# Will this change to a Trainium2 kernel pass its check?

The kernel runs 3 model parts in a row (pythia410, gru, glmedge) on the 8 cores of one Trainium2 chip. It is written with Tile and Bass and kept as a source tree under src/, which a build step joins into one file. The check builds it, runs it in the instruction-level simulator with the race detector on, and compares the outputs with a reference. The source before the change passes.

## The change

~~~diff
--- a/src/common/norms.py
+++ b/src/common/norms.py
@@ -1,15 +1,13 @@
 from src.common.matmul import accumulate
 from src.common.types import ALU, F32, I32, P
 MAGIC = 1597463007.0
-def row_stats(core, name, tiles, eps):
-    n, half = len(tiles), tiles[0].shape[1] // 2
-    stats = core.tile(f"{name}_stats", (n, 2, 6), F32, bufs=2)
-    both = core.tile(f"{name}_both", (n, 2), F32, bufs=2)
-    for t, rows in enumerate(tiles):
-        for h in range(2):
-            core.dve.bn_stats(out=stats[:, t, h, :], in_=rows[:, h * half:(h + 1) * half])
-        core.dve.bn_aggr(out=both[:, t, :], in_=stats[:, t])
-    return both, [rsqrt(core, name, both[:, t, 1:2], eps) for t in range(n)]
+def row_stats(core, name, rows, eps):
+    half = rows.shape[1] // 2
+    stats, both = core.tile(f"{name}_stats", (2, 6), F32, bufs=2), core.tile(f"{name}_both", (2,), F32, bufs=2)
+    for h in range(2):
+        core.dve.bn_stats(out=stats[:, h, :], in_=rows[:, h * half:(h + 1) * half])
+    core.dve.bn_aggr(out=both[:], in_=stats[:])
+    return both[:, 0:1], rsqrt(core, name, both[:, 1:2], eps)
 def row_scale(core, out, rows, mean, scale):
     core.dve.tensor_scalar(out=out, in0=rows, scalar1=mean, scalar2=scale, op0=ALU.subtract, op1=ALU.mult)
 def rsqrt(core, name, var, eps):
@@ -20,7 +18,7 @@
     dve.tensor_scalar(out=half, in0=v, scalar1=-0.5, scalar2=None, op0=ALU.mult)
     dve.tensor_scalar(out=guess.bitcast(I32), in0=v.bitcast(I32), scalar1=-0.5, scalar2=MAGIC, op0=ALU.mult, op1=ALU.add)
     now = guess
-    for _ in range(4):
+    for _ in range(3):
         dve.tensor_scalar(out=part, in0=now, scalar1=now, scalar2=half, op0=ALU.mult, op1=ALU.mult)
         dve.tensor_scalar(out=y, in0=part, scalar1=1.5, scalar2=now, op0=ALU.add, op1=ALU.mult)
         now = y
--- a/src/pythia/combine.py
+++ b/src/pythia/combine.py
@@ -1,3 +1,4 @@
+from src.common.matmul import accumulate
 from src.common.transpose import flip
 from src.common.types import ALU, F32
 from src.pythia import config as c
@@ -10,9 +11,13 @@
     core, plan = me.core, me.plan
     me.y = me.tile("y", c.GROUP, bufs=3)
     sum_ = me.tile("sum", c.GROUP, dtype=F32)
-    core.dve.tensor_tensor(out=sum_[:], in0=me.got[:, 0], in1=me.got[:, 1], op=ALU.add)
-    for r in range(2, 8):
-        core.dve.tensor_tensor(out=sum_[:], in0=sum_[:], in1=me.got[:, r], op=ALU.add)
+    if me.g == c.GROUPS - 1:
+        sum_ = core.banks.mm(c.GROUP)
+        accumulate(core, sum_[:], [(core.consts.ident, me.got[:, r]) for r in range(8)])
+    else:
+        core.dve.tensor_tensor(out=sum_[:], in0=me.got[:, 0], in1=me.got[:, 1], op=ALU.add)
+        for r in range(2, 8):
+            core.dve.tensor_tensor(out=sum_[:], in0=sum_[:], in1=me.got[:, r], op=ALU.add)
     core.dve.scalar_tensor_tensor(out=me.y[:], in0=sum_[:], scalar=plan.out_bias[:, 0:1],
                                   in1=plan.x_mine[:, me.tokens], op0=ALU.add, op1=ALU.add)
 def hand_over(me):
--- a/src/pythia/norm.py
+++ b/src/pythia/norm.py
@@ -18,11 +18,10 @@
         x = self.core.ins["pythia410_x"].rearrange("(g r i) d -> g (r i) d", g=c.GROUPS, r=CORES)
         parts = [(self.x[2], self.x[2][(g - 1) * PART:g * PART], x[g, bass.ds(rank * PART, PART), :]) for g in range(1, c.GROUPS)]
         return self.core.load("py_x_mine", self.core.sp, parts)
-    def stats(self, tiles):
-        self.ln = row_stats(self.core, "py_ln", [self.x[t][:] for t in tiles], c.EPS)
-    def rows(self, t, place):
-        both, scale = self.ln
-        row_scale(self.core, self.x[t][:], self.x[t][:], both[:, place, 0:1], scale[place])
+    def stats(self, t):
+        self.mean, self.scale = row_stats(self.core, "py_ln", self.x[t][:], c.EPS)
+    def rows(self, t):
+        row_scale(self.core, self.x[t][:], self.x[t][:], self.mean, self.scale)
     def _turn(self, t):
         blocks = self.x[t][:].rearrange("t (h p l) -> t h l p", h=2, l=4)
         bank = self.core.banks.flip(c.K_BLOCKS, 128)
--- a/src/pythia/streams.py
+++ b/src/pythia/streams.py
@@ -5,19 +5,16 @@
     for me in groups:
         for name in ("flat", "asked", "max", "hidden", "turned", "weighed", "mixed", "out", "shares", "total", "x", "sent"):
             setattr(me, f"at_{name}", Event())
+        me.at_half = [me.at_flat, me.at_flat] if me.g else [Event(), me.at_flat]
 def norms(norm, groups, at_mine, places):
-    yield Piece("dve 5.2", needs=[norm.at_first])
-    norm.stats((0, 1))
-    for t in range(2):
+    for t, loaded in enumerate([norm.at_first, norm.at_first, at_mine]):
+        yield Piece("dve 2.4", needs=[loaded])
+        norm.stats(t)
         yield Piece("dve .55")
-        norm.rows(t, t)
-    for t in range(2):
-        yield Piece("pe .7 act 1.0", bank="flip", gives=[groups[0].at_flat] if t else (), free=not t)
-        norm.turn_first(t)
-    yield Piece("dve 2.6", needs=[at_mine])
-    norm.stats((2,))
-    yield Piece("dve .55")
-    norm.rows(2, 0)
+        norm.rows(t)
+        if t < 2:
+            yield Piece("pe .7 act 1.0", bank="flip", gives=[groups[0].at_half[t]], free=True)
+            norm.turn_first(t)
     yield Piece("pe .7 act 1.1", bank="flip")
     norm.turn_mine()
     parts = [Event() for _ in places]
@@ -30,7 +27,7 @@
 def feed(groups, at_qkv, at_rope):
     for me in groups:
         for t in range(2):
-            yield Piece("pe 1.6 dve .65", needs=[at_qkv, me.at_flat], bank="mm", free=not t)
+            yield Piece("pe 1.6 dve .65", needs=[*at_qkv, me.at_half[t]], bank="mm", free=not t)
             qkv.rows(me, t)
         yield Piece("dve .6", needs=[at_rope])
         rope.turn(me)
@@ -82,7 +79,7 @@
         combine.send(me, two_back)
 def sums(groups, at_residual):
     for me in groups:
-        yield me.piece("dve 3.4", needs=[me.at_shares, at_residual, *([groups[me.g - 3].at_sent] if me.g > 2 else [])], gives=[me.at_total])
+        yield me.piece("dve 3.4" if me.g < 4 else "pe 1.1 dve .5", needs=[me.at_shares, at_residual, *([groups[me.g - 3].at_sent] if me.g > 2 else [])], gives=[me.at_total])
         combine.total(me)
         if me.g < 4:
             yield me.piece("dve .2 pool .1", gives=[me.at_x], lag=ODD)
--- a/src/pythia/weights.py
+++ b/src/pythia/weights.py
@@ -30,7 +30,11 @@
         core.dve.tensor_copy(out=tile[:], in_=bank[:].rearrange("p l (i h) -> p h l i", h=2))
     return [tile[:].rearrange("p h l i -> p (h l) i") for tile in out]
 def scale_qkv(core, plan, gains, k):
-    core.dve.tensor_scalar(out=plan.qkv[:, :, k, :], in0=plan.qkv_raw[:, :, k, :], scalar1=gains[:, k, 0:1], scalar2=None, op0=ALU.mult)
+    out, raw, gain = plan.qkv[:, :, k, :], plan.qkv_raw[:, :, k, :], gains[:, k, 0:1]
+    if k % 3 == 2:
+        core.act.mul(out=out, in_=raw, mul=gain)
+    else:
+        core.dve.tensor_scalar(out=out, in0=raw, scalar1=gain, scalar2=None, op0=ALU.mult)
 def qkv_bias(core, plan, biases, rows):
     wide = core.tile("py_wide", (c.K_BLOCKS, 128))
     core.act.copy(out=wide[:], in_=biases[:, :, 1:2].to_broadcast((P, c.K_BLOCKS, 128)))
--- a/src/schedule.py
+++ b/src/schedule.py
@@ -35,7 +35,7 @@
         core.arena.span("glm_values", 24 * 512)
         self.gru = Gru(core, GruPlan(core), self.groups)
         self.glm = Glm(core, GlmPlan(core))
-        for name in ("gains", "qkv", "up", "rope", "residual", "cols", "gates", "mlp", "glm"):
+        for name in ("gains", "scaled", "qkv", "up", "rope", "residual", "cols", "gates", "mlp", "glm"):
             setattr(self, f"at_{name}", Event())
     def places(self):
         gru, glm = self.gru.plan, self.glm.plan
@@ -55,7 +55,7 @@
             "sums": streams.sums(groups, self.at_residual),
             "attention": streams.attention(groups, out_bank),
             "maxima": streams.maxima(groups),
-            "feed": streams.feed(groups, self.at_qkv, self.at_rope),
+            "feed": streams.feed(groups, (self.at_qkv, self.at_scaled), self.at_rope),
             "out": streams.out(groups, self.at_down, gru.at_driven),
             "up": streams.up(groups, self.at_up),
             "qkv weights": self.qkv_weights(),
@@ -98,7 +98,7 @@
         yield Piece("pe .3 dve .3", needs=[self.at_vec], bank="flip", gives=[self.at_gains])
         self.gains, self.biases = py_weights.turn_vec(core, self.vec)
         for k in range(py_config.K_BLOCKS):
-            yield Piece("dve .27", needs=[self.at_qkv_raw], free=True)
+            yield Piece("act .5" if k % 3 == 2 else "dve .27", needs=[self.at_qkv_raw], free=True, gives=[self.at_scaled] if k == 7 else ())
             py_weights.scale_qkv(core, py, self.gains, k)
         yield Piece("act 1.0 pe 1.6 act .5", bank="mm", gives=[self.at_qkv])
         py_weights.qkv_bias(core, py, self.biases, self.rows)
~~~

## Review

The diff makes combine.total put the last group's sum into a PSUM bank through accumulate, while the old code summed in SBUF on the DVE. What are the shape and dtype of me.got, who fills it, and which lines read me.y after total in src/pythia/combine.py?

~~~text
$ cat -n src/pythia/combine.py | sed -n '1,60p'
1	from src.common.transpose import flip
2	from src.common.types import ALU, F32
3	from src.pythia import config as c
4	def send(me, two_back):
5	    me.got = me.plan.got[me.g % 2]
6	    if two_back:
7	        me.core.exchange.hold(two_back.x_next)
8	    me.core.exchange.scatter(me.got[:], me.share[:])
9	def total(me):
10	    core, plan = me.core, me.plan
11	    me.y = me.tile("y", c.GROUP, bufs=3)
12	    sum_ = me.tile("sum", c.GROUP, dtype=F32)
13	    core.dve.tensor_tensor(out=sum_[:], in0=me.got[:, 0], in1=me.got[:, 1], op=ALU.add)
14	    for r in range(2, 8):
15	        core.dve.tensor_tensor(out=sum_[:], in0=sum_[:], in1=me.got[:, r], op=ALU.add)
16	    core.dve.scalar_tensor_tensor(out=me.y[:], in0=sum_[:], scalar=plan.out_bias[:, 0:1],
17	                                  in1=plan.x_mine[:, me.tokens], op0=ALU.add, op1=ALU.add)
18	def hand_over(me):
19	    me.odd = me.tile("odd", 128, bufs=4)
20	    me.x_next = me.plan.x_next[:, me.g % 2]
21	    me.core.dve.tensor_copy(out=me.odd[:], in_=me.y[:, 1::2])
22	    me.core.exchange.gather(me.x_next, me.odd[:])
23	def emit(me):
24	    core = me.core
25	    rows = me.tile("rows", 2, 128)
26	    bank = core.banks.flip(2, 128)
27	    flip(core, [(bank[:, t, :], me.y[:, t * 128:t * 128 + 128]) for t in range(2)])
28	    core.act.copy(out=rows[:], in_=bank[:])
29	    core.collected[0].send(me.tokens.start, c.GROUP, rows, lambda out, rank: out[:, rank * 128:rank * 128 + 128].rearrange("(t p) m -> p t m", t=2))
30	def store(me):
31	    me.core.collected[0].store(me.tokens.start, c.GROUP)
~~~

In src/pythia/combine.py send fills me.got, a plan tile picked by me.g % 2, through core.exchange.scatter (lines 5-8); emit and hand_over read me.y; got's shape was not shown. Hazard one: remote arrivals in got now read by PE rather than DVE may lack a wait. Which lines of src/common/exchange.py wait for the arrivals, on which engine, and what marks the tile written?

~~~text
$ cat -n src/common/exchange.py | sed -n '1,60p'
1	from contextlib import contextmanager
2	from src.common.types import CORES
3	EVERYONE = [list(range(CORES))]
4	class Exchange:
5	    def __init__(self, core, link):
6	        self.core, self.link, self.used = core, link, 0
7	    def gather(self, dst, src, pattern="R p f -> S p R f"):
8	        self._send(dst, src, repeat=pattern)
9	    def scatter(self, dst, src, pattern="R p S f -> S p R f"):
10	        self._send(dst, src, rearrange=pattern)
11	    def _send(self, dst, src, **pattern):
12	        arrived = self.link.sems[self.used]
13	        self.used += 1
14	        total = self.link.remote_dma_broadcast_einops(dst, src, remote_sem=arrived, **pattern)
15	        self.link.wait_inc(arrived, total, acquire=[dst])
16	    def hold(self, place):
17	        self.core.pool.keepalive_nop([self.core.pool.lower_ap(place)])
18	@contextmanager
19	def opened(core, places, count):
20	    with core.tc.collective(replica_groups=EVERYONE, shared_outs=[tile[:] for tile in places], sems=count) as link:
21	        core.exchange = Exchange(core, link)
22	        yield
23	        assert core.exchange.used == count, (core.exchange.used, count)
~~~

src/common/exchange.py line 15 answers it in part: wait_inc acquires dst on the arrival semaphore, without naming an engine; line 17 makes Pool hold a place before a scatter. The diff retimes pieces and events in src/pythia/streams.py. Which events order feed, norms, send and sums there, and can feed run before qkv weights or x_t for t 1 are emitted?

~~~text
$ cat -n src/pythia/streams.py | sed -n '1,80p'
1	from src.common.weave import Event, Piece
2	from src.pythia import attend, combine, config as c, mlp, qkv, rope, rowmax
3	FLAT, SHARES, ODD, FIRST = 6.0, 9.5, 5.5, 6.0
4	def events(groups):
5	    for me in groups:
6	        for name in ("flat", "asked", "max", "hidden", "turned", "weighed", "mixed", "out", "shares", "total", "x", "sent"):
7	            setattr(me, f"at_{name}", Event())
8	def norms(norm, groups, at_mine, places):
9	    yield Piece("dve 5.2", needs=[norm.at_first])
10	    norm.stats((0, 1))
11	    for t in range(2):
12	        yield Piece("dve .55")
13	        norm.rows(t, t)
14	    for t in range(2):
15	        yield Piece("pe .7 act 1.0", bank="flip", gives=[groups[0].at_flat] if t else (), free=not t)
16	        norm.turn_first(t)
17	    yield Piece("dve 2.6", needs=[at_mine])
18	    norm.stats((2,))
19	    yield Piece("dve .55")
20	    norm.rows(2, 0)
21	    yield Piece("pe .7 act 1.1", bank="flip")
22	    norm.turn_mine()
23	    parts = [Event() for _ in places]
24	    for me, place, there in zip(groups[1:], places, parts):
25	        yield Piece("pool .1", gives=[there], lag=FLAT + 1.5 * me.g)
26	        norm.gather(me.g, place)
27	    for me, there in zip(groups[1:], parts):
28	        yield Piece("dve 1.0", needs=[there], gives=[me.at_flat])
29	        norm.join(me.g)
30	def feed(groups, at_qkv, at_rope):
31	    for me in groups:
32	        for t in range(2):
33	            yield Piece("pe 1.6 dve .65", needs=[at_qkv, me.at_flat], bank="mm", free=not t)
34	            qkv.rows(me, t)
35	        yield Piece("dve .6", needs=[at_rope])
36	        rope.turn(me)
37	        yield Piece("pe .45 dve .9", needs=[groups[me.g - 2].at_mixed] if me.g > 1 else (), bank="flip", gives=[me.at_asked])
38	        qkv.turn(me)
39	def up(groups, at_up):
40	    for me in groups:
41	        needs = [me.at_flat, at_up] + ([groups[me.g - 1].at_weighed] if me.g else []) + ([groups[me.g - 2].at_out] if me.g > 1 else [])
42	        for f in range(c.FF_BLOCKS):
43	            last = f == c.FF_BLOCKS - 1
44	            yield me.piece("pe 1.1 act .5" if f else "pe 1.1 act 1.8", needs=needs, bank="mm", free=True, gives=[me.at_hidden] if last else ())
45	            mlp.up(me, f)
46	def maxima(groups):
47	    for me in groups:
48	        for t, part, h in rowmax.parts(me):
49	            keys = min(rowmax.PART, rowmax.n_keys(me, t) - part * rowmax.PART) / rowmax.PART
50	            yield me.piece(f"pe {.08 + .27 * keys} dve {.12 + .5 * keys}", needs=[me.at_asked], bank="attn", free=True)
51	            rowmax.part(me, t, part, h)
52	        yield me.piece("dve .1 pe .3 dve .35", bank="flip", gives=[me.at_max])
53	        rowmax.rows(me)
54	def attention(groups, out_bank):
55	    for me in groups:
56	        weighed, blocks = {}, range(0, 2 * me.g + 2, 2)
57	        for r in blocks:
58	            weighed[r] = Event()
59	            for h in range(c.MY_HEADS):
60	                first = r == 0 and h == 0
61	                yield me.piece("pe .5 act 1.9" if first else "pe .5 act .6", needs=[me.at_max, me.at_hidden], bank="attn", free=True,
62	                            gives=([weighed[r]] + [me.at_weighed] * (r == blocks[-1])) if h else ())
63	                attend.weigh(me, r, h)
64	            if r:
65	                yield me.piece("pe .3", needs=[weighed[r - 2]], free=True, hold=out_bank if r == 2 else None)
66	                attend.mix(me, r - 2)
67	        yield me.piece("pe .3 dve .55", needs=[weighed[blocks[-1]]], hold=None if me.g else out_bank, drop=out_bank)
68	        attend.mix(me, blocks[-1])
69	        attend.divide(me)
70	        yield me.piece("pe .15 act .4", bank="flip", gives=[me.at_mixed])
71	        attend.turn(me)
72	def out(groups, at_down, at_driven):
73	    for me in groups:
74	        for b in range(0, 8, 2):
75	            last = b == 6
76	            used = [at_driven[me.g - 2]] if last and me.g > 1 else []
77	            yield me.piece("pe 1.36 dve .7" if b % 4 else "pe 1.36 act .6", needs=[me.at_mixed, me.at_hidden, at_down, *used], bank="mm", free=not last,
78	                        gives=[me.at_out] if last else ())
79	            mlp.out(me, b)
80	        two_back = groups[me.g - 2] if me.g > 1 else None
~~~

Streams lines 14-16 release at_flat after turn_first for t 1, and feed lines 31-34 waited on it before qkv.rows; with the change t 0 waits on at_half[0] and the events in at_qkv; send and sums lie after line 80. Hazard two: qkv.rows may read a half not yet turned. Which columns does each turn_first write, into which tile, in src/pythia/norm.py?

~~~text
$ cat -n src/pythia/norm.py | sed -n '1,60p'
1	import concourse.bass as bass
2	from src.common.norms import row_scale, row_stats
3	from src.common.transpose import flip
4	from src.common.types import CORES
5	from src.pythia import config as c
6	PART = c.GROUP // CORES
7	class Norm:
8	    def __init__(self, core, groups):
9	        self.core, self.groups = core, groups
10	        self.x = [core.tile("py_x", (c.DIM,), bufs=3) for _ in range(3)]
11	        for me in groups:
12	            me.flat = me.tile(f"flat{me.g}", c.K_BLOCKS, c.GROUP)
13	        self.mine = core.tile("py_parts", (c.GROUPS - 1, c.K_BLOCKS, PART))
14	    def fetch_first(self):
15	        x = self.core.ins["pythia410_x"]
16	        return self.core.load("py_x", self.core.sp, [(self.x[t], self.x[t][:], x[t * 128:t * 128 + 128, :]) for t in range(2)])
17	    def fetch_mine(self, rank):
18	        x = self.core.ins["pythia410_x"].rearrange("(g r i) d -> g (r i) d", g=c.GROUPS, r=CORES)
19	        parts = [(self.x[2], self.x[2][(g - 1) * PART:g * PART], x[g, bass.ds(rank * PART, PART), :]) for g in range(1, c.GROUPS)]
20	        return self.core.load("py_x_mine", self.core.sp, parts)
21	    def stats(self, tiles):
22	        self.ln = row_stats(self.core, "py_ln", [self.x[t][:] for t in tiles], c.EPS)
23	    def rows(self, t, place):
24	        both, scale = self.ln
25	        row_scale(self.core, self.x[t][:], self.x[t][:], both[:, place, 0:1], scale[place])
26	    def _turn(self, t):
27	        blocks = self.x[t][:].rearrange("t (h p l) -> t h l p", h=2, l=4)
28	        bank = self.core.banks.flip(c.K_BLOCKS, 128)
29	        flip(self.core, [(bank[:, k, :], blocks[:, k // 4, k % 4, :]) for k in range(c.K_BLOCKS)])
30	        return bank
31	    def turn_first(self, t):
32	        self.core.act.copy(out=self.groups[0].flat[:, :, t * 128:t * 128 + 128], in_=self._turn(t)[:])
33	    def turn_mine(self):
34	        self.core.act.copy(out=self.mine[:], in_=self._turn(2)[:].rearrange("p k (g i) -> p g k i", i=PART))
35	    def gather(self, g, place):
36	        self.groups[g].parts = place.rearrange("p (r k i) -> p r k i", r=CORES, i=PART)
37	        self.core.exchange.gather(self.groups[g].parts, self.mine[:, g - 1], "R p k i -> S p R k i")
38	    def join(self, g):
39	        me = self.groups[g]
40	        self.core.dve.tensor_copy(out=me.flat[:].rearrange("p k (r i) -> p r k i", i=PART), in_=me.parts)
~~~

Norm line 32 answers it: turn_first(t) writes columns t*128 to t*128+128 of groups[0].flat on ACT, and line 40 writes the flat of later groups on DVE. Hazard three: scale_qkv for k 2 and 5 now writes plan.qkv on ACT. Which columns of flat and which part of plan.qkv does qkv.rows, the call in feed line 34, read for one t, in src/pythia/qkv.py?

~~~text
$ cat -n src/pythia/qkv.py | sed -n '1,50p'
1	from src.common.matmul import accumulate
2	from src.common.transpose import flip
3	from src.common.types import ALU
4	from src.pythia import config as c
5	def rows(me, t):
6	    core, plan = me.core, me.plan
7	    if t == 0:
8	        me.qk = me.tile("qk", 2, 4, c.HEAD, bufs=2)
9	    bank = core.banks.mm(3, 128)
10	    accumulate(core, bank[:], [(me.block(k)[:, t * 128:t * 128 + 128], plan.qkv[:, :, k, :]) for k in range(c.K_BLOCKS)])
11	    flat = bank[:].rearrange("p i m -> p (i m)")
12	    core.dve.tensor_tensor(out=me.qk[:, t].rearrange("p h e -> p (h e)"), in0=flat[:, :256], in1=plan.qkv_bias[:, :256], op=ALU.add)
13	    core.dve.tensor_tensor(out=plan.values[:, 2 * me.g + t, :, :c.HEAD], in0=flat[:, 256:].rearrange("p (h e) -> p h e", h=c.MY_HEADS),
14	                           in1=plan.qkv_bias[:, 256:].rearrange("p (h e) -> p h e", h=c.MY_HEADS), op=ALU.add)
15	def turn(me):
16	    core, heads = me.core, me.plan.heads
17	    me.queries = heads.queries[me.g % 2]
18	    bank = core.banks.flip(2, 2, 128)
19	    flip(core, [(bank[:, i, t, :], me.qk[:, t, 2 * i:2 * i + 2, :].rearrange("p h e -> p (h e)")) for i in range(2) for t in range(2)])
20	    for h in range(c.MY_HEADS):
21	        rows = slice(h * 64, h * 64 + 64)
22	        core.dve.tensor_copy(out=me.queries[:c.HEAD, h, :], in_=bank[rows, 0].rearrange("p t m -> p (t m)"))
23	        core.dve.tensor_copy(out=heads.keys[:c.HEAD, h, me.tokens], in_=bank[rows, 1].rearrange("p t m -> p (t m)"))
~~~

Src/pythia/qkv.py line 10 answers it: rows(me, t) reads only the t*128 columns of each block and, for each k, plan.qkv[:, :, k, :], so part k 2 or 5 from ACT is read by PE. Hazards four to six: stale callers of row_stats or stats, the dtype of ident beside got, and the mm bank of the last sum. Where over src are these defined and used?

~~~text
$ grep -rnE 'row_stats|rsqrt\(|def (mm|accumulate|flip|attn|block|piece|tile)\b|ident\b|GROUPS? *=|K_BLOCKS *=|\bgot\b|x_next *=|at_qkv\b|class Piece|at_total|scale_qkv' src
src/gru/mlp.py:40:    core.pe.transpose(out=bank[:], in_=y[:], identity=core.consts.ident)
src/gru/plan.py:5:        def tile(name, *dims, **how):
src/pythia/streams.py:30:def feed(groups, at_qkv, at_rope):
src/pythia/streams.py:33:            yield Piece("pe 1.6 dve .65", needs=[at_qkv, me.at_flat], bank="mm", free=not t)
src/pythia/streams.py:85:        yield me.piece("dve 3.4", needs=[me.at_shares, at_residual, *([groups[me.g - 3].at_sent] if me.g > 2 else [])], gives=[me.at_total])
src/pythia/streams.py:93:        yield me.piece("pe .15 act .4 pool .2", needs=[me.at_total], bank="flip", gives=[arrived, me.at_sent], lag=FIRST)
src/pythia/norm.py:2:from src.common.norms import row_scale, row_stats
src/pythia/norm.py:22:        self.ln = row_stats(self.core, "py_ln", [self.x[t][:] for t in tiles], c.EPS)
src/pythia/config.py:3:GROUP = 256
src/pythia/config.py:4:GROUPS = TOKENS // GROUP
src/pythia/config.py:6:K_BLOCKS = DIM // 128
src/pythia/rowmax.py:21:        accumulate(core, bank[:, split - first:last - first], [(q, keys[:, h, split:last]), (consts.ident, consts.keys_after)])
src/pythia/rowmax.py:32:            core.pe.transpose(out=bank[0:1, h, t * 128:t * 128 + 128], in_=neg[:, t, h:h + 1], identity=core.consts.ident)
src/pythia/plan.py:7:        def tile(name, *dims, **how):
src/pythia/plan.py:21:        self.got = [tile(f"got{i}", 8, c.GROUP) for i in range(2)]
src/pythia/plan.py:22:        self.x_next = tile("x_next", 2, 8, 128)
src/pythia/plan.py:30:    def block(self, k):
src/pythia/plan.py:32:    def tile(self, name, *dims, **how):
src/pythia/plan.py:34:    def piece(self, ops, **how):
src/pythia/weights.py:32:def scale_qkv(core, plan, gains, k):
src/pythia/attend.py:17:            accumulate(core, bank[:, i, cols], [(consts.ident, consts.before_keys), (keys[:, h, block * 128:block * 128 + 128], me.queries[:, h, cols])])
src/pythia/combine.py:5:    me.got = me.plan.got[me.g % 2]
src/pythia/combine.py:8:    me.core.exchange.scatter(me.got[:], me.share[:])
src/pythia/combine.py:13:    core.dve.tensor_tensor(out=sum_[:], in0=me.got[:, 0], in1=me.got[:, 1], op=ALU.add)
src/pythia/combine.py:15:        core.dve.tensor_tensor(out=sum_[:], in0=sum_[:], in1=me.got[:, r], op=ALU.add)
src/pythia/combine.py:20:    me.x_next = me.plan.x_next[:, me.g % 2]
src/schedule.py:42:        return [*self.py.got, self.py.x_next, *gru.trail[1:], gru.every, *gru.all_hid, glm.every, glm.mix]
src/schedule.py:58:            "feed": streams.feed(groups, self.at_qkv, self.at_rope),
src/schedule.py:102:            py_weights.scale_qkv(core, py, self.gains, k)
src/schedule.py:103:        yield Piece("act 1.0 pe 1.6 act .5", bank="mm", gives=[self.at_qkv])
src/common/transpose.py:1:def flip(core, blocks):
src/common/transpose.py:4:        core.pe.transpose(out=out, in_=src, identity=core.consts.ident[:n, :n])
src/common/arena.py:24:    def tile(self, name, dims, dtype=BF16, bufs=1, over=None, within=None, rows=P, room=0):
src/common/banks.py:8:    def mm(self, *dims):
src/common/banks.py:10:    def flip(self, *dims):
src/common/weave.py:10:class Piece:
src/common/consts.py:6:        names = ("ident", "ones", "mean", "keys_after", "before_keys")
src/common/consts.py:11:        self._line(nc, self.ident, ALU.is_equal, 0.0, 1.0)
src/common/matmul.py:1:def accumulate(core, out, pairs, first=True, last=True, resume=False):
src/common/norms.py:4:def row_stats(core, name, tiles, eps):
(47 lines in all)
~~~

The listing was cut at 40 of 47 lines, so further callers of row_stats stay open. src/common/arena.py line 24 gives BF16 and bufs 1 as tile defaults, and src/pythia/plan.py lines 21-22 give got and x_next. The last group allocates sum and then leaves it unwritten, while py_ln_stats shrinks. How does src/common/arena.py place tiles, and when does a slot become free?

~~~text
$ cat -n src/common/arena.py | sed -n '1,70p'
1	from math import prod
2	from src.common.types import BF16, F32, I32, P
3	SIZE = {BF16: 2, F32: 4, I32: 4}
4	GRAIN = 32
5	class Arena:
6	    def __init__(self, pool, limit=212_000):
7	        self.pool, self.limit, self.end = pool, limit, 0
8	        self.spans = {}
9	        self.taken = {}
10	    def span(self, name, size, over=None, within=None):
11	        size = -(-size // GRAIN) * GRAIN
12	        if within:
13	            start, room = self.spans[within]
14	            first = start + self.taken.get(within, 0)
15	            self.taken[within] = first + size - start
16	            assert self.taken[within] <= room, (name, within)
17	        elif over is None:
18	            first, self.end = self.end, self.end + size
19	            assert self.end <= self.limit, (name, self.end)
20	        else:
21	            first = over if isinstance(over, int) else self.spans[over][0]
22	        self.spans[name] = (first, size)
23	        return first
24	    def tile(self, name, dims, dtype=BF16, bufs=1, over=None, within=None, rows=P, room=0):
25	        each = -(-max(room, prod(dims)) * SIZE[dtype] // GRAIN) * GRAIN
26	        if name not in self.spans:
27	            self.span(name, each * bufs, over, within)
28	        first, size = self.spans[name]
29	        assert each * bufs <= size, (name, each, bufs, size)
30	        return self.pool.tile([rows, *dims], dtype, name=name, tag=name, bufs=bufs, offset=first)
31	    def after(self, name):
32	        first, size = self.spans[name]
33	        return first + size
~~~

In src/common/arena.py a tile name gets one span, placed fresh, within another, or over another (lines 12-21), so two names can share bytes by over; when a slot becomes free was not shown. Hazard seven: feed starting early may allocate over bytes norm still uses. Which tiles of src/pythia/plan.py lie over others, and which dtype have got and the outputs of block, tile and piece?

~~~text
$ cat -n src/pythia/plan.py | sed -n '1,60p'
1	from src.common.types import F32
2	from src.common.weave import Piece
3	from src.pythia import config as c
4	from src.pythia.heads import Heads
5	class Plan:
6	    def __init__(self, core):
7	        def tile(name, *dims, **how):
8	            return core.tile(f"py_{name}", dims, **how)
9	        self.qkv_raw = tile("qkv_raw", 3, c.K_BLOCKS, 128)
10	        self.up_raw = tile("up_raw", c.K_BLOCKS, c.MY_FF)
11	        self.qkv = tile("qkv", 3, c.K_BLOCKS, 128)
12	        self.up = tile("up", c.K_BLOCKS, c.MY_FF)
13	        self.down = tile("down", c.FF_BLOCKS, c.DIM)
14	        self.o = tile("o", c.DIM)
15	        self.qkv_bias = tile("qkv_bias", 384, dtype=F32)
16	        self.up_bias = tile("up_bias", c.FF_BLOCKS, dtype=F32)
17	        self.out_bias = tile("out_bias", 1, dtype=F32)
18	        self.cos, self.sin = tile("cos", c.TILES, c.ROT), tile("sin", c.TILES, c.ROT)
19	        self.x_mine = tile("x_mine", c.TOKENS)
20	        self.heads = Heads(core)
21	        self.got = [tile(f"got{i}", 8, c.GROUP) for i in range(2)]
22	        self.x_next = tile("x_next", 2, 8, 128)
23	        self.values = tile("values", c.TILES, c.MY_HEADS, c.HEAD + 1)
24	class Group:
25	    def __init__(self, core, plan, g):
26	        self.core, self.plan, self.g = core, plan, g
27	        self.tokens = slice(g * c.GROUP, (g + 1) * c.GROUP)
28	        self.last_block = 2 * g + 1
29	        self.weights = {}
30	    def block(self, k):
31	        return self.flat[:, k, :]
32	    def tile(self, name, *dims, **how):
33	        return self.core.tile(f"py_{name}", dims, **how)
34	    def piece(self, ops, **how):
35	        return Piece(ops, lead=c.LAST_LEAD if self.g == c.GROUPS - 1 else 0.0, **how)
~~~

Src/pythia/plan.py answers it: lines 9-23 name no over, got is BF16 by default, block is flat[:, k, :], and piece adds only a lead. Hazard seven is still open beyond the plan. Src/schedule.py line 42 lists got and x_next among shared places. Which places receive norm.gather, and what stands in qkv_weights beside the new act pieces, the gains and the qkv_bias piece?

~~~text
$ cat -n src/schedule.py | sed -n '18,97p'
18	    "steps": 0.16, "sums": 0.93, "qkv weights": 3.84, "up weights": 1.76, "gru weights": 0.18, "attention": 0.6, "maxima": 0.54,
19	    "out": 0.5, "feed": 0.46, "up": 0.26, "norms": 0.55, "rope angles": -0.03, "late loads": -1.32, "batch0": 0.5,
20	    "glm": 0.03, "rows": 0.08, "keys": -0.19, "batch1": 0.43, "batch2": 0.14, "batch3": 0.2, "batch4": -0.09,
21	}
22	def run(tc, ins, outs):
23	    with tc.sbuf_pool(name="arena", bufs=1) as sbuf, tc.psum_pool(name="banks", bufs=1) as psum:
24	        with tc.manual_schedule():
25	            program = Program(Core(tc, ins, outs, sbuf, psum))
26	            with opened(program.core, program.places(), EXCHANGES):
27	                program.run()
28	class Program:
29	    def __init__(self, core):
30	        self.core = core
31	        self.py = PythiaPlan(core)
32	        self.groups = [Group(core, self.py, g) for g in range(py_config.GROUPS)]
33	        streams.events(self.groups)
34	        self.norm = Norm(core, self.groups)
35	        core.arena.span("glm_values", 24 * 512)
36	        self.gru = Gru(core, GruPlan(core), self.groups)
37	        self.glm = Glm(core, GlmPlan(core))
38	        for name in ("gains", "qkv", "up", "rope", "residual", "cols", "gates", "mlp", "glm"):
39	            setattr(self, f"at_{name}", Event())
40	    def places(self):
41	        gru, glm = self.gru.plan, self.glm.plan
42	        return [*self.py.got, self.py.x_next, *gru.trail[1:], gru.every, *gru.all_hid, glm.every, glm.mix]
43	    def early_places(self):
44	        x_next, every = (tile[:].rearrange("p a r t -> p (a r t)") for tile in (self.py.x_next, self.gru.plan.every))
45	        return [*(tile[:].rearrange("p r i t -> p (r i t)") for tile in self.gru.plan.all_hid), every, x_next]
46	    def run(self):
47	        self.begin()
48	        groups, gru, glm = self.groups, self.gru, self.glm
49	        last = groups[-1]
50	        weave, out_bank = Weave(BANKS), Lock()
51	        weave.fill = self.warm.fill
52	        weave.clock.update(pe=BEGIN, act=ACT_BEGIN)
53	        self.streams = {
54	            "steps": gru.steps(),
55	            "sums": streams.sums(groups, self.at_residual),
56	            "attention": streams.attention(groups, out_bank),
57	            "maxima": streams.maxima(groups),
58	            "feed": streams.feed(groups, self.at_qkv, self.at_rope),
59	            "out": streams.out(groups, self.at_down, gru.at_driven),
60	            "up": streams.up(groups, self.at_up),
61	            "qkv weights": self.qkv_weights(),
62	            "up weights": self.up_weights(),
63	            "rope angles": self.rope_angles(),
64	            "late loads": self.late_loads(weave),
65	            "gru weights": self.gru_weights(),
66	            "norms": streams.norms(self.norm, groups, self.at_mine, self.early_places()),
67	            "glm": glm.main(gru.at_down[0], lambda: gru.y_first, groups[-2].at_hidden, last.at_asked, last.at_hidden, self.rank, out_bank),
68	            "rows": streams.rows(groups),
69	            "keys": glm.turn_keys(self.at_up),
70	            **{f"batch{b}": gru.batch(b) for b in range(len(BATCHES))},
71	        }
72	        for name, stream in self.streams.items():
73	            weave.add(name, stream, LEADS[name])
74	        weave.run()
75	    def begin(self):
76	        core, py = self.core, self.py
77	        self.warm = Warm(core)
78	        self.warm.fill(BEGIN)
79	        self.norm.at_first = self.norm.fetch_first()
80	        self.rank = core.rank(core.sp)
81	        self.at_mine = self.norm.fetch_mine(self.rank)
82	        self.vec, self.rows, self.at_vec, self.at_qkv_raw, self.angles, self.at_angles = py_weights.fetch_first(core, py)
83	        self.at_up_raw = py_weights.fetch_up(core, py)
84	        self.at_down = py_weights.fetch_out(core, py)
85	    def late_loads(self, weave):
86	        core, gru = self.core, self.gru.plan
87	        yield Piece("sp 1.0", needs=[self.groups[-1].at_flat])
88	        core.sp.keepalive_nop([core.sp.lower_ap(self.groups[-1].flat[:])])
89	        now = {"now": weave.clock["sp"]}
90	        self.x_cols, _ = py_weights.fetch_my_columns(core, self.rank, event=self.at_cols, **now)
91	        yield Piece("sp 8.0")
92	        self.h0, _ = gru_weights.fetch_gates(core, gru, self.rank, event=self.at_gates, **now)
93	        yield Piece("sp 4.0")
94	        self.gru_vec, _ = gru_weights.fetch_mlp(core, gru, event=self.at_mlp, **now)
95	        self.glm_vec, self.angles_glm, _ = glm_weights.fetch_constants(core, event=self.at_glm, **now)
96	    def qkv_weights(self):
97	        core, py = self.core, self.py
~~~

Src/schedule.py lines 43-45 give the norm.gather places as all_hid, every and x_next; qkv_weights runs beyond line 97, so its act pieces are not in this listing. Hazard eight: join(4) reads x_next while peers may hand_over group 0. Hazards four and six stay open. Which complete lists of row_stats callers, banks.mm users and core.act.mul uses does src hold, and where are BANKS and psum used?

~~~text
$ grep -rnE 'row_stats|banks\.mm|\bBANKS\b|psum|\.mul\(|norm\.stats|norm\.rows|self\.free|\.free\b|mul=' src
src/gru/mlp.py:7:    bank = core.banks.mm(wide[2])
src/gru/mlp.py:21:        bank = core.banks.mm(rows)
src/gru/mlp.py:31:    bank = core.banks.mm(rows)
src/gru/project.py:6:    bank = core.banks.mm(n, c.SEQS)
src/gru/weights.py:42:    bank = core.banks.mm(512)
src/pythia/streams.py:10:    norm.stats((0, 1))
src/pythia/streams.py:13:        norm.rows(t, t)
src/pythia/streams.py:18:    norm.stats((2,))
src/pythia/streams.py:20:    norm.rows(2, 0)
src/pythia/norm.py:2:from src.common.norms import row_scale, row_stats
src/pythia/norm.py:22:        self.ln = row_stats(self.core, "py_ln", [self.x[t][:] for t in tiles], c.EPS)
src/pythia/mlp.py:8:    bank = core.banks.mm(c.GROUP)
src/pythia/mlp.py:15:    bank = core.banks.mm(2, c.GROUP)
src/pythia/weights.py:37:    bank = core.banks.mm(3, 128)
src/pythia/weights.py:50:    core.act.mul(out=plan.up[:, k, :], in_=plan.up_raw[:, k, :], mul=gains[:, k, 2:3])
src/pythia/weights.py:53:    bank = core.banks.mm(512)
src/pythia/qkv.py:9:    bank = core.banks.mm(3, 128)
src/schedule.py:1:from src.common.banks import BANKS
src/schedule.py:23:    with tc.sbuf_pool(name="arena", bufs=1) as sbuf, tc.psum_pool(name="banks", bufs=1) as psum:
src/schedule.py:25:            program = Program(Core(tc, ins, outs, sbuf, psum))
src/schedule.py:50:        weave, out_bank = Weave(BANKS), Lock()
src/common/core.py:10:    def __init__(self, tc, ins, outs, sbuf, psum):
src/common/core.py:16:        self.arena, self.banks = Arena(sbuf), Banks(psum)
src/common/banks.py:2:BANKS = {"mm": 2, "attn": 2, "out": 1, "step": 1, "flip": 1, "warm": 1}
src/common/banks.py:7:        return self.pool.tile(shape, dtype, name=name or use, tag=use, bufs=BANKS[use])
src/common/weave.py:14:        self.needs, self.gives, self.lag, self.bank, self.free = needs, gives, lag, bank, free
src/common/weave.py:62:        s[3] = first_end if piece.free else t
src/common/norms.py:4:def row_stats(core, name, tiles, eps):
src/common/norms.py:30:    bank = core.banks.mm(P)
src/common/norms.py:38:    bank = core.banks.mm(P)
src/glmedge/project.py:11:    bank = core.banks.mm(2, c.SEQS)
src/glmedge/weights.py:29:    bank = core.banks.mm(512)
src/glmedge/qkv.py:9:    bank = core.banks.mm(5, c.MINE)
src/glmedge/qkv.py:14:    bank = core.banks.mm(128)
~~~

The complete list has norm.py line 22 as the single row_stats call and streams as the stats callers, both rewritten; weights.py line 50 already does core.act.mul with a gains column; pythia/mlp.py line 8 takes the same mm(c.GROUP); BANKS gives mm two slots. Hazard nine: the last sums piece names no bank. How does src/common/weave.py treat bank, free, needs and gives when it chooses the emission order?

~~~text
$ cat -n src/common/weave.py | sed -n '1,75p'
1	HOP = 0.12
2	ENGINES = ("pe", "act", "dve", "pool", "sp")
3	AGE = 0.04
4	class Event:
5	    def __init__(self):
6	        self.at = None
7	class Lock:
8	    def __init__(self):
9	        self.held, self.at = False, 0.0
10	class Piece:
11	    def __init__(self, ops, needs=(), gives=(), lag=0.0, bank=None, free=False, hold=None, drop=None, lead=0.0):
12	        words = ops.split()
13	        self.ops = list(zip(words[::2], map(float, words[1::2])))
14	        self.needs, self.gives, self.lag, self.bank, self.free = needs, gives, lag, bank, free
15	        self.hold, self.drop, self.lead = hold, drop, lead
16	class Weave:
17	    def __init__(self, banks):
18	        self.clock = dict.fromkeys(ENGINES, 0.0)
19	        self.banks = {use: [0.0] * n for use, n in banks.items()}
20	        self.streams = []
21	        self.log = []
22	        self.fill = None
23	    def add(self, name, stream, lead):
24	        self.streams.append([name, stream, lead, 0.0, next(stream, None)])
25	    def start(self, ready, piece):
26	        if any(e.at is None for e in piece.needs) or (piece.hold and piece.hold.held):
27	            return None
28	        times = [ready, self.clock[piece.ops[0][0]], *(e.at for e in piece.needs)]
29	        if piece.bank:
30	            times.append(min(self.banks[piece.bank]))
31	        if piece.hold:
32	            times.append(piece.hold.at)
33	        return max(times)
34	    def run(self):
35	        while any(s[4] for s in self.streams):
36	            best = None
37	            for s in self.streams:
38	                at = self.start(s[3], s[4]) if s[4] else None
39	                if at is None:
40	                    continue
41	                ready = max([s[3], *(e.at for e in s[4].needs)])
42	                turn = at - s[2] - s[4].lead - AGE * (at - ready)
43	                if best is None or turn < best[0]:
44	                    best = (turn, at, s)
45	            assert best, ("streams wait for each other", [s[0] for s in self.streams if s[4]])
46	            self.issue(best[2], best[1])
47	    def issue(self, s, at):
48	        name, stream, _, _, piece = s
49	        t, pe = at, self.clock["pe"]
50	        for i, (engine, cost) in enumerate(piece.ops):
51	            t = max(t + HOP if i else t, self.clock[engine]) + cost
52	            self.clock[engine] = t
53	            if i == 0:
54	                first_end = t
55	        if piece.bank:
56	            free = self.banks[piece.bank]
57	            free[free.index(min(free))] = t
58	        self.log.append((at, t, name))
59	        if self.fill and piece.ops[0][0] == "pe":
60	            self.fill(at - pe)
61	        s[4] = next(stream, None)
62	        s[3] = first_end if piece.free else t
63	        for event in piece.gives:
64	            event.at = t + piece.lag
65	        if piece.hold:
66	            piece.hold.held = True
67	        if piece.drop:
68	            piece.drop.held, piece.drop.at = False, t + piece.lag
~~~

Weave lines 26-33 and 61-64 answer it: a piece is emitted once its needs have times, its code runs before its gives are set, and bank only shifts times. Hazard one remains, the PE wait on arrivals in got, and so does the sum tile that the last group leaves untouched. What does lib/concourse say on wait_inc's acquire and on a tile that is never written or released?

~~~text
$ grep -rnE 'def wait_inc|acquire=|acquire:|never (been )?(written|used|read|accessed|released)|unused tile|(no|without) (writer|access|any access)|not (been )?released|def keepalive_nop' lib/concourse
(library or docs, not printed)
~~~

Square_exchange.py line 523 and mesh.py line 106, in lib, say of their own output buffer, named in acquire, that its consumers wait for the peers' writes, whichever the engine, so a PE reader of got likely waits too. Those lines did not show what becomes of a tile never written; that stays open, as does hazard eight. Does the changed kernel pass the check?

## Verdict

1. The change splits stats by tile, drops one Newton step, moves scale_qkv for k 2 and 5 to ACT, lets feed start on half a group, and sums the last group in PSUM.
2. Halves: norm.py line 32 writes columns t*128 to t*128+128 of flat; qkv.py line 10 reads the same columns. Weave lines 61-64 run a piece's code before its gives, so emission follows the data.
3. Scaling: weights.py line 50 already uses act.mul with a gains column. The new at_scaled is given at k 7, in the stream that later gives at_qkv.
4. Callers: norm.py line 22 is the single row_stats call; its stats callers are rewritten. Three Newton steps likely reach F32 precision; the body of rsqrt was not read beyond what the diff prints.
5. Arrivals: DVE read got after the acquire in exchange.py line 15. The two kernels in lib let the consumers of the buffer they acquire wait, so PE likely waits. Weave's bank only shifts times, and mm has two slots; total holds one and drains it on DVE.
6. The cross-core reuse of x_next by norm.gather and hand_over stays open but weighs little.
7. The untouched sum tile of the last group stays open; a refusal there is the largest risk left, yet likely does not occur. The outcome is likely a pass.

Forecast: passes.

## The check

~~~text
tile_stack_pythia410_gru_glmedge.py: 45 modules, 1404 lines
Relative error of output 0 in the simulator: 3.653e-03
Relative error of output 1 in the simulator: 4.902e-03
Relative error of output 2 in the simulator: 6.004e-03
1 passed
~~~

## What the pass rests on

The changed kernel passed with relative errors 3.653e-03, 4.902e-03 and 6.004e-03, so the sum tile that the last group leaves unwritten was not refused. The candidate guard is the acquire of got in src/common/exchange.py line 15, ahead of the new PE reads. The grep pointed to lib/concourse/tile.py lines 629 and 651. What does that text say of a wait whose acquire leaves out the received buffer?

~~~text
$ cat -n lib/concourse/tile.py | sed -n '615,694p'
(library or docs, not printed)
~~~

The candidate guard is the acquire of got in src/common/exchange.py line 15, which the last group now needs on PE; the wait_inc of the collective is likely defined near the text the grep pointed to in lib/concourse/tile.py. Where in that file is wait_inc defined, and which errors does it name about acquire?

~~~text
$ grep -rnE 'wait_inc\(|acquire\b.*(must|empty|raise|needs|require)|not acquire|no acquire|never waited' lib/concourse/tile.py
(library or docs, not printed)
~~~

The text says that a collective's token does not stand for the readiness of data, and that acquire and acquire_for_writing on wait_inc state it, so a wait that leaves got out of acquire likely leaves its PE readers unguarded. The grep gave the definition at lib/concourse/tile.py line 727. What does that definition accept for acquire, and is an empty list refused?

~~~text
$ cat -n lib/concourse/tile.py | sed -n '727,805p'
(library or docs, not printed)
~~~

By the definition in lib/concourse/tile.py, acquire takes buffers filled by the peers' sends (or filled here, on the core itself, by a reduce= broadcast that was given a local_sem=), and what this core later reads from them or writes to them waits for the arrivals, as does what it writes into an SBUF write block common to them; acquire_for_writing takes buffers that the peers read, over RDMA or from Shared HBM, or that this core's own local_sem= sends read, and of this core's later accesses to these only the writes wait. The patch announces the last group's arrivals with acquire_for_writing, so the count stays and the read wait goes. Does the new PE sum then lose its order against the peers' writes into got?

The acquire of got in src/common/exchange.py line 15 makes the first reader wait until the peers' shares have arrived. In the changed kernel that reader for the last group is PE, through accumulate in combine.total. With acquire_for_writing the same semaphore and count are announced, but reads of got do not wait for them. PE is then likely left with only older orders, so its matmul reads and the peers' writes into got have no order, and the race detector should name a data race on got.

~~~diff
--- a/src/pythia/combine.py
+++ b/src/pythia/combine.py
@@ -6,7 +6,14 @@
     me.got = me.plan.got[me.g % 2]
     if two_back:
         me.core.exchange.hold(two_back.x_next)
-    me.core.exchange.scatter(me.got[:], me.share[:])
+    exchange = me.core.exchange
+    if me.g < c.GROUPS - 1:
+        exchange.scatter(me.got[:], me.share[:])
+    else:
+        arrived = exchange.link.sems[exchange.used]
+        exchange.used += 1
+        count = exchange.link.remote_dma_broadcast_einops(me.got[:], me.share[:], remote_sem=arrived, rearrange="R p S f -> S p R f")
+        exchange.link.wait_inc(arrived, count, acquire_for_writing=[me.got[:]])
 def total(me):
     core, plan = me.core, me.plan
     me.y = me.tile("y", c.GROUP, bufs=3)
~~~

The build succeeds and the run stops with a RaceCondition between a PE matmul read of py_got0 and a peer's remote write of the last group's shares into it.

~~~text
tile_stack_pythia410_gru_glmedge.py: 45 modules, 1411 lines
E   concourse.bass_interp.WorkerRaceCondition: Worker process crashed during simulation: 3 (exit code 1), 4 (exit code 1), 5 (exit code 1), 6 (exit code 1), 7 (exit code 1), 8 (exit code 1)
E   Worker 3 raised bass_rust.RaceCondition: Multi-core race on py_got0_139: prior op issued by core 0, current op issued by core 2 (detected on core 2)
E   READ(py_got0_139) without proper synchronization with prior op WRITE(py_got0_139) that updates collective_32_88 to 14, but this READ only waited on collective_32_88 >= 0.
E   Prior Instruction I-6683 :  PL RemoteDMABroadcastHostgenTriggerAnt wait:S[DVE_88]>=452 out=[dt.bfloat16@py_got0_139_set:[[2048, 128], [1, 2048]]] in=[dt.bfloat16@py_share_6432_set:[[2048, 128], [1, 2048]]] contiguous_bytes=512 remote_sem=133 remote_sem_name=collective_32_88 local_sem_update=SyncUpdate(sync_type='semaphore', id=181, ant_name='DMAHOSTGEN1_88', update_mode='sem-add-imm', update_value=16, update_reg=None) src_stride_d=512 src_stride_i=262144 src_stride_j=0 dst_stride_s=512 dst_stride_i=262144 dst_stride_j=0 dim_i=128 dim_j=1 dst_shared=False cce=0 cce_dtype=0 replica_group_size=8 port_peer_only=False  layer=timed_kernel
E   Current Instruction I-7466 :  PE Matmult wait:S[DMAHOSTGEN1_88]>=144 out=[dt.float32@mm_7465_set:[[256, 128], [1, 256]]] in=[dt.bfloat16@py_got0_139_set:[[2048, 128], [1, 256]], dt.bfloat16@consts_102_set:[[640, 128], [1, 128]]] start_tensor_calc=True stop_tensor_calc=False tile_size=(128, 128) tile_position=(0, 0) ldweights=False  update:S[PE_88]++1 layer=timed_kernel
E   Prior WRITE AP: PhysicalAccessPattern(ap=[[2048, 128], [1, 256]], offset=0, dtype=dt.bfloat16, dynamic_ap_info=None, memref='py_got0_139', memsetref='py_got0_139_set', shape_register=None, bass_ap=None)
E   Current READ AP: PhysicalAccessPattern(ap=[[2048, 128], [1, 256]], offset=0, dtype=dt.bfloat16, dynamic_ap_info=None, memref='py_got0_139', memsetref='py_got0_139_set', shape_register=None, bass_ap=None)
E   Shadow view of prior WRITE:757
E   Shadow view of current READ:757
E   Prior Instruction Traceback:
E     File "test_sim_stack_pythia410_gru_glmedge.py", line 1161, in test_tile_stack_pythia410_gru_glmedge
E       _rtest()
E     File "test_sim_stack_pythia410_gru_glmedge.py", line 867, in test_tile_stack_pythia410_gru_glmedge
E       _ret = tile_stack_pythia410_gru_glmedge_kernel(tc, ins, outs)
E     File "src/main.py:8, in tile_stack_pythia410_gru_glmedge_kernel
E       schedule__run(tc, ins, outs)
E     File "src/schedule.py:27, in schedule__run
E       program.run()
E     File "src/schedule.py:74, in run
E       weave.run()
E     File "src/common/weave.py:46, in run
E       self.issue(best[2], best[1])
E     File "src/common/weave.py:61, in issue
E       s[4] = next(stream, None)
E     File "src/pythia/streams.py:79, in pythia_streams__out
E       pythia_combine__send(me, two_back)
E     File "src/pythia/combine.py:15, in pythia_combine__send
E       count = exchange.link.remote_dma_broadcast_einops(me.got[:], me.share[:], remote_sem=arrived, rearrange="R p S f -> S p R f")
E     File "concourse/tile.py", line 989, in remote_dma_broadcast_einops
E     File "concourse/bass.py", line 830, in remote_dma_broadcast_einops
E   Current Instruction Traceback:
E     File "test_sim_stack_pythia410_gru_glmedge.py", line 1161, in test_tile_stack_pythia410_gru_glmedge
E       _rtest()
E     File "test_sim_stack_pythia410_gru_glmedge.py", line 867, in test_tile_stack_pythia410_gru_glmedge
E       _ret = tile_stack_pythia410_gru_glmedge_kernel(tc, ins, outs)
E     File "src/main.py:8, in tile_stack_pythia410_gru_glmedge_kernel
E       schedule__run(tc, ins, outs)
E     File "src/schedule.py:27, in schedule__run
...
E     File "src/common/matmul.py:4, in common_matmul__accumulate
E       core.pe.matmul(out=out, lhsT=lhs, rhs=rhs, start=first and i == 0,
E   caused by RuntimeError: in instruction I-7466: OpDebugInfo(OpDebugInfoData { op_name: None, tensorizer_id: None, filename: Some("tile_stack_pythia410_gru_glmedge.py"), lineno: Some(285), bass_funcname: Some("common_matmul__accumulate"), kernel_name: Some("test_tile_stack_pythia410_gru_glmedge:timed_kernel"), 
E   (The other workers' errors are in this exception's `raised`, and on stderr.)
1 failed
~~~

## Why

The changed kernel passed. For the last group, combine.total now has PE read got through accumulate, and _send in src/common/exchange.py line 15 names the scatter's destination, got, in acquire. With that group's arrivals announced through acquire_for_writing instead, the run stopped with RaceCondition: core 2's PE Matmult read py_got0 having waited only on collective_32_88 >= 0, while core 0's RemoteDMABroadcast write of it updates that semaphore to 14. This bears out acquire as the guard of that read. The runs do not isolate the half-group events, the ACT scaling, the three Newton steps or the reuse of x_next.

To carry away: with the last group's got named in acquire, the sum's reads of it held; with got named in acquire_for_writing alone, the PE read of it raced with a peer's write.

Read before the verdict: src/pythia/combine.py:1-60, src/common/exchange.py:1-60, src/pythia/streams.py:1-80, src/pythia/norm.py:1-60, src/pythia/qkv.py:1-50, src/common/arena.py:1-70, src/pythia/plan.py:1-60, src/schedule.py:18-97, src/common/weave.py:1-75.
